# Will this change to a Trainium2 kernel pass its check?

The kernel runs 3 model parts in a row (sana, mpt1b, qwenmoe) on the 8 cores of one Trainium2 chip. It is written with Tile and Bass and kept as a source tree under src/, which a build step joins into one file. The check builds it, runs it in the instruction-level simulator with the race detector on, and compares the outputs with a reference. The source before the change passes.

## The change

~~~diff
--- /dev/null
+++ b/src/probe.py
@@ -0,0 +1,38 @@
+from src.common.kit import BF, P
+def buffers():
+    return {
+        "pr.src": ("c", 0, (P, 1024), BF),
+        "pr.d1": ("ring", 0, (P, 8, 1024), BF),
+        "pr.d2": ("ring", 49152, (P, 8, 1024), BF),
+    }
+def run(k):
+    nc, b = k.nc, k.buf
+    nc.vector.memset(b["pr.src"][:], 1.0).then_inc(k.sem("pr.v"), 1)
+    nc.gpsimd.wait_ge(k.sem("pr.v"), 1)
+    n = 0
+    base = 0
+    def send(dst, src, i, **kw):
+        nc.gpsimd.remote_dma_broadcast_einops(dst, src, remote_sem=k.sem(f"pr{i}"), local_sem=k.sem("pr.sent"), **kw)
+    flat1, flat2 = b["pr.d1"][:].rearrange("p r f -> p (r f)"), b["pr.d2"][:].rearrange("p r f -> p (r f)")
+    i = 0
+    sent = 0
+    for name in "ABCDEF":
+        for rep in range(4 if name in "AB" else 2):
+            d = (flat1, flat2)[rep % 2]
+            if name == "A":
+                send(d[:, 0:2048].rearrange("p (r f) -> p r f", r=8), b["pr.src"][:, 0:256], i, repeat="R p f -> S p R f")
+            if name == "B":
+                send(d[:, 0:2048].rearrange("p (r f) -> p r f", r=8), b["pr.src"][:, 0:256], i, repeat="R (a p) f -> S (R p) a f", sizes=dict(a=8))
+            if name == "C":
+                send(d[:, 0:4096].rearrange("p (r f) -> p r f", r=8), b["pr.src"][:, 0:512], i, repeat="R p f -> S p R f")
+            if name == "D":
+                send(d.rearrange("p (r f) -> p r f", r=8), b["pr.src"][:], i, repeat="R p f -> S p R f")
+            if name == "E":
+                send(d[:, 0:4096].rearrange("p (r f) -> p r f", r=8), b["pr.src"][:, 0:512], i, repeat="R (a p) f -> S (R p) a f", sizes=dict(a=8))
+            if name == "F":
+                send(d.rearrange("p (r f) -> p r f", r=8), b["pr.src"][:], i, repeat="R (a p) f -> S (R p) a f", sizes=dict(a=8))
+            sent += 16
+            nc.gpsimd.wait_ge(k.sem(f"pr{i}"), 16)
+            i += 1
+    nc.gpsimd.wait_ge(k.sem("pr.sent"), sent)
+
--- a/src/schedule.py
+++ b/src/schedule.py
@@ -3,6 +3,7 @@
 from src.common.arena import open_arena, place
 from src.common.kit import Kit, P
 from src.common.section import section
+from src import probe
 from src.mpt1b import alibi, attend, qkv
 from src.mpt1b import config as mpt
 from src.mpt1b import down as m_down
@@ -56,6 +57,9 @@
             qwen_mix(k)
         store_rows(k, 1, 2, k.buf["m.y1_2"])
         k.nc.sync.dma_start(out=outs[2][:, :], in_=k.buf["q.y2"][:].rearrange("t r c -> t (r c)"))
+        place(k, probe.buffers())
+        with section(k, "probe"):
+            probe.run(k)
 def sana_loads(k, loads):
     exchange.open_doors(k)
     ln_in.load(k, 0)
~~~

## Review

The diff adds src/probe.py, which sends broadcasts into two ring tiles at the end of the program. The first question is what schedule.py does before and after the insertion point, and which sections and buffers precede it.

~~~text
$ cat -n src/schedule.py | sed -n '1,80p'
1	from contextlib import ExitStack
2	from src.common import acts, consts, exchange, stream
3	from src.common.arena import open_arena, place
4	from src.common.kit import Kit, P
5	from src.common.section import section
6	from src.mpt1b import alibi, attend, qkv
7	from src.mpt1b import config as mpt
8	from src.mpt1b import down as m_down
9	from src.mpt1b import ln_in as m_ln_in
10	from src.mpt1b import ln_mid as m_ln_mid
11	from src.mpt1b import out as m_out
12	from src.mpt1b import plan as m_plan
13	from src.mpt1b import up as m_up
14	from src.qwenmoe import attend as q_attend
15	from src.qwenmoe import keys
16	from src.qwenmoe import out as q_out
17	from src.qwenmoe import plan as q_plan
18	from src.qwenmoe import project as q_project
19	from src.sana import down, ln_in, ln_mid, mix, out, plan, project, state, up
20	SANA_SENDS = 1 + 4 * 8
21	MPT_SENDS = 3 * 3
22	TAIL_SENDS = 3 * 2 + 1
23	def store_rows(k, out, t, name):
24	    k.nc.sync.dma_start(out=k.outs[out][t * P : (t + 1) * P, :], in_=name.rearrange("p r c -> p (r c)"))
25	def run(tc, ins, outs):
26	    with ExitStack() as stack:
27	        k = Kit(tc, ins, outs)
28	        open_arena(stack, k)
29	        consts.tables(k)
30	        alibi.table(k)
31	        keys.table(k)
32	        for buffers in (consts.BUFFERS, plan.BUFFERS, m_plan.BUFFERS, m_plan.MLP_BUFFERS, q_plan.EARLY_BUFFERS, q_plan.BUFFERS):
33	            place(k, buffers)
34	        first = plan.loads(k)
35	        m_first, m_ups, m_downs = m_plan.loads(k)
36	        q_keys, q_first, q_last = q_plan.loads(k)
37	        stream.place_loads(k, [*first, *m_first, *q_keys, *m_ups, *m_downs, *q_first, *q_last])
38	        with section(k, "rows"):
39	            sana_loads(k, [*first, *m_first])
40	            sana(k)
41	            for i in range(3):
42	                m_ln_in.keep_residual(k, i)
43	            stream.issue(k, [*q_keys, *m_ups, *m_downs[0:2]])
44	            mpt_attention(k)
45	            m_up.wait_input(k, k.nc.sync)
46	            stream.issue(k, [*m_downs[2:4], *q_first])
47	        with section(k, "mlp"):
48	            mpt_mlp(k)
49	        for t in range(4):
50	            store_rows(k, 0, t, k.buf["y0"][:, t])
51	        with section(k, "tokens"):
52	            qwen_scores(k, q_last)
53	        for i in range(2):
54	            store_rows(k, 1, i, k.buf[f"m.y1_{i}"])
55	        with section(k, "decode"):
56	            qwen_mix(k)
57	        store_rows(k, 1, 2, k.buf["m.y1_2"])
58	        k.nc.sync.dma_start(out=outs[2][:, :], in_=k.buf["q.y2"][:].rearrange("t r c -> t (r c)"))
59	def sana_loads(k, loads):
60	    exchange.open_doors(k)
61	    ln_in.load(k, 0)
62	    ln_in.load(k, 1)
63	    k.core = k.nc.sync.partition_id()
64	    k.head0 = plan.first_column(k.nc.sync, k.core)
65	    stream.issue(k, loads[0:2])
66	    project.load_head_rows(k)
67	    ln_in.load(k, 2)
68	    ln_in.load(k, 3)
69	    stream.issue(k, loads[2:3])
70	    out.load(k)
71	    stream.issue(k, loads[3:])
72	    consts.load(k)
73	    project.load_column_rows(k)
74	    alibi.load(k)
75	    keys.load(k)
76	def sana(k):
77	    acts.use(k, acts.LOG_EXP)
78	    state.clear(k)
79	    ln_mid.clear(k)
80	    up.clear(k)
~~~

The probe section is written after the last output stores, which follow the decode section, and place is called just before it. The next question is how src/common/arena.py places the regions "c" and "ring", and what bounds and sharing it enforces.

~~~text
$ cat -n src/common/arena.py | sed -n '1,80p'
1	from concourse import mybir
2	from src.common.kit import F32, P
3	BASE = 16_512
4	REGIONS = {"ring": 103_680, "a": 18_432, "b": 18_432, "c": 17_920, "keep": 18_432, "work": 35_904}
5	ACC, FLIP, SIDE = (0, 1, 2, 3), (4, 5, 6), 7
6	def start_of(region):
7	    names = list(REGIONS)
8	    return BASE + sum(REGIONS[n] for n in names[: names.index(region)])
9	def open_arena(stack, k):
10	    nc = k.nc
11	    assert nc.sbuf_base <= BASE, nc.sbuf_base
12	    slab = nc.sbuf_tensor("arena", [P, BASE + sum(REGIONS.values()) - nc.sbuf_base], mybir.dt.uint8)
13	    stack.enter_context(slab)
14	    for b in range(8):
15	        k.buf[f"bank{b}"] = stack.enter_context(nc.psum_tensor(f"bank{b}", [P, 512], F32))
16	    k.full = [k.sem(f"full{b}") for b in range(8)]
17	    k.free = [k.sem(f"free{b}") for b in range(8)]
18	def place(k, buffers):
19	    for name, (region, offset, shape, dtype) in buffers.items():
20	        size = dtype_size(dtype)
21	        for n in shape[1:]:
22	            size *= n
23	        assert offset % 32 == 0 and offset + size <= REGIONS[region], (name, offset, size)
24	        k.buf[name] = k.nc.alloc_sbuf_tensor_at(name, list(shape), dtype, offset=start_of(region) + offset)
25	def dtype_size(dtype):
26	    return 4 if dtype == F32 else 2
~~~

The placement helper checks that an offset is a multiple of 32 and that the buffer ends within its region, and has no check for overlaps; pr.d1 takes ring bytes 0 to 16384 and pr.d2 49152 to 65536. The hazards are stale ring or c owners, missing cross-core readiness, arrival counts of 16, 19 new semaphores, and reuse of pr.d1 and pr.d2. Which buffers in src lie in those regions?

~~~text
$ grep -rnE '"(ring|c)",|'"'"'ring'"'"'|alloc_sbuf' src
src/qwenmoe/plan.py:14:    "q.z": ("ring", TAIL, (ROWS, 2048), BF),
src/qwenmoe/plan.py:15:    "q.h": ("ring", TAIL + 4096, (P, CHUNKS, ROWS), BF),
src/sana/plan.py:11:    "x": ("c", 0, (P, TILES, DIM), BF),
src/sana/plan.py:16:    "y0": ("c", 0, (P, TILES, 8, COLS), BF),
src/common/arena.py:24:        k.buf[name] = k.nc.alloc_sbuf_tensor_at(name, list(shape), dtype, offset=start_of(region) + offset)
src/common/stream.py:6:    return ("ring", WIDE * j)
src/common/stream.py:8:    return ("ring", NARROW * j)
src/common/stream.py:11:        k.buf[name] = k.nc.alloc_sbuf_tensor_at(name, [P, *shape], BF, offset=start_of(region) + offset)
~~~

y0 lies at c offset 0 and is stored to DRAM at schedule.py line 50; the pr.src memset overlaps it. Streams and q.z, q.h use the ring. What does the rest of schedule.py do on gpsimd and with the ring, through the decode section?

~~~text
$ cat -n src/schedule.py | sed -n '150,215p'
150	    for i in range(3):
151	        m_ln_mid.normalize(k, i)
152	        m_ln_mid.turn(k, i)
153	    for g in range(8):
154	        keys.turn(k, g)
155	    for g in range(5, 8):
156	        m = 46 + g
157	        k.nc.gpsimd.wait_ge(k.free[4 + m % 3], m // 3 + 1)
158	    for t in range(4):
159	        k.nc.gpsimd.wait_ge(exchange.arrival(k, "y0", t), 16)
160	    k.nc.gpsimd.wait_ge(k.sem("sent"), 16 * (SANA_SENDS + MPT_SENDS))
161	def mpt_mlp(k):
162	    acts.use(k, acts.GELU)
163	    for i in range(2):
164	        for g in range(2):
165	            m_up.step(k, i, g)
166	        if i:
167	            m_down.reduce(k, 0)
168	        for g in range(2):
169	            m_up.turn(k, i, g)
170	        m_down.step(k, i, 0)
171	        m_down.step(k, i, 1)
172	        if i:
173	            acts.use(k, acts.LOG_EXP)
174	            q_project.load(k)
175	            q_project.norm(k)
176	        m_down.step(k, i, 2)
177	        m_down.step(k, i, 3)
178	        m_down.scatter(k, i)
179	def qwen_scores(k, loads):
180	    q_project.project(k)
181	    q_project.rotate(k)
182	    acts.use(k, acts.GELU)
183	    m_up.step(k, 2, 0)
184	    q_attend.score(k)
185	    m_down.reduce(k, 1)
186	    m_up.step(k, 2, 1)
187	    stream.issue(k, loads)
188	    q_attend.top(k)
189	    m_up.turn(k, 2, 0)
190	    m_up.turn(k, 2, 1)
191	    acts.use(k, acts.LOG_EXP)
192	    q_attend.soften(k)
193	    for c in range(4):
194	        m_down.step(k, 2, c)
195	    m_down.scatter(k, 2)
196	    for i in range(2):
197	        k.nc.gpsimd.wait_ge(exchange.arrival(k, "y1", i), 16)
198	def qwen_mix(k):
199	    q_attend.mix(k)
200	    m_down.reduce(k, 2)
201	    q_attend.send(k)
202	    q_out.step(k)
203	    k.nc.gpsimd.wait_ge(exchange.arrival(k, "y1", 2), 16)
204	    k.nc.gpsimd.wait_ge(k.sem("sent"), 16 * (SANA_SENDS + MPT_SENDS + TAIL_SENDS + 2))
~~~

This read asks which other q tiles have an offset, in src/qwenmoe/plan.py.

~~~text
$ cat -n src/qwenmoe/plan.py | sed -n '1,70p'
1	from src.common.kit import BF, F32, P
2	from src.common.stream import TAIL, narrow
3	from src.mpt1b import config as mpt
4	from src.qwenmoe.config import CHUNKS, COLS, EXTRA, PAST, ROWS, TOKENS
5	from src.sana import config as sana
6	CORE = ("core_a", "core_b", "hbm")
7	SHARDS = {
8	    "qwenmoe_w_q": (None, CORE), "qwenmoe_w_k": (None, CORE), "qwenmoe_w_v": (None, CORE), "qwenmoe_w_o": (None, CORE),
9	    "qwenmoe_b_q": (CORE,), "qwenmoe_b_k": (CORE,), "qwenmoe_b_v": (CORE,),
10	    "qwenmoe_k_past": (None, CORE, None, None), "qwenmoe_v_past": (None, CORE, None, None),
11	}
12	EARLY_BUFFERS = {"q.delta": ("keep", 17504, (P, TOKENS, TOKENS), BF)}
13	BUFFERS = {
14	    "q.z": ("ring", TAIL, (ROWS, 2048), BF),
15	    "q.h": ("ring", TAIL + 4096, (P, CHUNKS, ROWS), BF),
16	    "q.qk": ("keep", 1408, (TOKENS, 4, 2, 64), F32),
17	    "q.v": ("keep", 3456, (TOKENS, COLS), F32),
18	    "q.c": ("keep", 4832, (TOKENS, 4, 2, 64), F32),
19	    "q.s": ("work", 10240, (TOKENS, 4, 2, 64), F32),
20	    "q.rot": ("work", 8192, (TOKENS, 4, 2, 64), F32),
21	    "q.qb": ("keep", 11552, (TOKENS, COLS), BF),
22	    "q.qm": ("work", 22880, (P, 2, TOKENS, TOKENS), BF),
23	    "q.sc": ("a", 12288, (TOKENS, 2, EXTRA), F32),
24	    "q.p": ("a", 14368, (TOKENS, 2, EXTRA), F32),
25	    "q.pb": ("a", 16448, (TOKENS, 2, PAST), BF),
26	    "q.res": ("b", 12928, (TOKENS, COLS), BF),
27	    "q.ss": ("b", 13952, (ROWS, 1), F32),
28	    "q.ln": ("b", 13984, (ROWS, 1), F32),
29	    "q.root": ("b", 14016, (ROWS, 1), F32),
30	    "q.top": ("b", 14048, (TOKENS, 2), F32),
31	    "q.sum": ("b", 14080, (TOKENS, 2), F32),
32	    "q.inv": ("b", 14112, (TOKENS, 2), F32),
33	    "q.pn": ("b", 14144, (TOKENS, 2), F32),
34	    "q.brow": ("b", 14208, (1, 3 * COLS), BF),
35	    "q.cos": ("b", 15744, (TOKENS, 64), BF),
36	    "q.sin": ("b", 15872, (TOKENS, 64), BF),
37	    "q.prod": ("b", 16000, (TOKENS, 2, 128), F32),
38	    "q.pm": ("work", 0, (P, 4, TOKENS, TOKENS), BF),
39	    "q.mx": ("work", 2048, (TOKENS, COLS), BF),
40	    "q.mixO": ("work", 2560, (P, 32), BF),
41	    "q.ys": ("work", 3136, (TOKENS, COLS), BF),
42	    "q.y2": ("work", 3648, (TOKENS, 8, COLS), BF),
43	    "q.mixT": ("keep", 10144, (P, 8, 32), BF),
44	}
45	def _chunks(source):
46	    return lambda slot: [(slot[:, :, :], source.rearrange("(c p) n -> p c n", p=P))]
47	def _cache(source):
48	    return lambda slot: [(slot[:, :, :], source.rearrange("b h (p s) e -> p (b h) (s e)", p=P))]
49	def _cache_loads(k, which, places, after):
50	    past = k.ins[f"qwenmoe_{which}_past"]
51	    name = which.upper()
52	    return [(f"q.{name}{j}", places[j], (16, 256), _cache(past[8 * j : 8 * j + 8]), after[j]) for j in range(2)]
53	def loads(k):
54	    i, square = k.ins, (CHUNKS, COLS)
55	    keys = _cache_loads(k, "k", (narrow(0), narrow(1)), (sana.KV + 6, sana.KV + 7))
56	    places = {"q": (narrow(10), mpt.QKV[2] + 1), "k": (narrow(11), mpt.OUT[2]), "v": (("work", 0), mpt.ATTEND[2] + 1)}
57	    first = [(f"q.w{n}", at, square, _chunks(i[f"qwenmoe_w_{n}"][:, :]), after) for n, (at, after) in places.items()]
58	    values = _cache_loads(k, "v", (narrow(3), narrow(4)), (mpt.UP[2][1], mpt.UP[2][1]))
59	    last = [("q.wo", narrow(2), square, _chunks(i["qwenmoe_w_o"][:, :]), mpt.UP[2][1])]
60	    return keys, first, values + last
~~~

Of the qwenmoe loads, q.wv is placed in region work and the others in narrow slots, whose size was not printed. This read asks for those sizes and how loads into the ring are issued, in src/common/stream.py.

~~~text
$ cat -n src/common/stream.py | sed -n '1,60p'
1	from src.common.arena import start_of
2	from src.common.kit import BF, P
3	WIDE, NARROW = 10_368, 8_192
4	TAIL = 12 * NARROW
5	def wide(j):
6	    return ("ring", WIDE * j)
7	def narrow(j):
8	    return ("ring", NARROW * j)
9	def place_loads(k, loads):
10	    for name, (region, offset), shape, _, _ in loads:
11	        k.buf[name] = k.nc.alloc_sbuf_tensor_at(name, [P, *shape], BF, offset=start_of(region) + offset)
12	def filled(k, name):
13	    return k.sem(f"filled.{name}")
14	def issue(k, loads):
15	    sp = k.nc.sync
16	    for name, _, _, parts, after in loads:
17	        if after is not None:
18	            sp.wait_ge(k.full[after % 4], after // 4 + 1)
19	        for slot_part, source in parts(k.buf[name]):
20	            sp.dma_start(out=slot_part, in_=source).then_inc(filled(k, name), 16)
~~~

The decode section calls q_out.step, in src/qwenmoe/out.py. This read asks which engines read the ring last there and what waits close the section.

~~~text
$ cat -n src/qwenmoe/out.py | sed -n '1,50p'
1	from src.common.exchange import arrival, gather_rows
2	from src.common.kit import ALU
3	from src.common.pe import chain
4	from src.common.stream import filled
5	from src.qwenmoe.config import CHUNKS, COLS, OUT, TOKENS
6	def step(k):
7	    nc, b, n = k.nc, k.buf, OUT
8	    nc.tensor.wait_ge(filled(k, "q.wo"), 16)
9	    nc.tensor.wait_ge(arrival(k, "qmix", 0), 16)
10	    nc.tensor.wait_ge(k.free[n % 4], n // 4)
11	    acc = k.bank[n % 4][0:TOKENS, 0:COLS]
12	    mixed = b["q.mixT"][:].rearrange("p r (h t) -> p (r h) t", h=2)
13	    chain(nc, acc, [(mixed[:, c, :], b["q.wo"][:, c, :]) for c in range(CHUNKS)]).then_inc(k.full[n % 4], 1)
14	    nc.vector.wait_ge(k.sem("q.res"), 16)
15	    nc.vector.wait_ge(k.full[n % 4], n // 4 + 1)
16	    nc.vector.tensor_tensor(b["q.ys"][:], acc, b["q.res"][:], op=ALU.add).then_inc(k.free[n % 4], 1)
17	    nc.gpsimd.wait_ge(k.free[n % 4], n // 4 + 1)
18	    gather_rows(k, b["q.y2"][:], b["q.ys"][:], arrival(k, "y2", 0))
19	    nc.gpsimd.wait_ge(arrival(k, "y2", 0), 16)
~~~

q.y2 arrivals are waited at out.py line 19, before the probe. The semaphore count in use is not known. Which pages in docs speak of remote broadcast ordering, arrival counts or limits on semaphores?

~~~text
$ grep -rnE 'remote_dma|remote_sem|SWDGE ring|semaphores? (limit|pool|are|left)|256 sem|descriptor ring' docs
(library or docs, not printed)
~~~

The grep in docs pointed to 02-tile.md lines 87 and 171, on other cores' writes and on the reset of remote rings. What rules for critical sections and placed tensors stand around them?

~~~text
$ cat -n docs/trainium-docs/programming-models/02-tile.md | sed -n '140,200p'
(library or docs, not printed)
~~~

By 02-tile.md, in a section with done= Tile holds a body instruction back until the preceding work on the tensors that it uses is done. By line 154, tensors that alloc_sbuf_tensor_at placed on shared bytes under different names count as aliases, except a tensor with a self-built SBTensorHandle; where code beyond the body meets the body, accesses to aliases are ordered as if they overlapped in one tensor. If section() passes done=, this covers the y0 store before the pr.src memset. The ring owners between 49152 and 65536 include MPT loads whose places are not yet seen. This read asks which slots src/mpt1b/plan.py gives to up and down loads and how many loads exist.

~~~text
$ cat -n src/mpt1b/plan.py | sed -n '1,80p'
1	from src.common.kit import BF, F32, P
2	from src.common.stream import narrow
3	from src.mpt1b.config import CHUNKS, COLS, DIM, MID, QKV, TILES
4	from src.sana import config as sana
5	CORE = ("core_a", "core_b", "hbm")
6	SHARDS = {
7	    "mpt1b_w_q": (None, CORE), "mpt1b_w_k": (None, CORE), "mpt1b_w_v": (None, CORE), "mpt1b_w_o": (None, CORE),
8	    "mpt1b_g_m": (CORE,), "mpt1b_w_up": (None, CORE), "mpt1b_w_down": (CORE, None), "mpt1b_slope": (CORE,),
9	}
10	BUFFERS = {
11	    "m.h": ("a", 0, (P, TILES, CHUNKS, P), BF),
12	    "m.mixT": ("b", 4608, (P, TILES, CHUNKS, P), BF),
13	    "m.h2T": ("a", 0, (P, TILES, CHUNKS, P), BF),
14	    "m.res": ("keep", 4832, (P, TILES, COLS), BF),
15	    "m.x1": ("keep", 7072, (P, TILES, COLS), F32),
16	    "m.alibi": ("keep", 13120, (P, 2, 384), F32),
17	    "m.slope": ("keep", 16192, (P, 2), BF),
18	    "m.neg": ("keep", 17472, (P, 2), F32),
19	    "mmidst": ("keep", 16224, (P, TILES, 1, 6), F32),
20	    "mmidgot": ("keep", 16320, (P, TILES, 8, 6), F32),
21	    "mlnst": ("keep", 16896, (P, TILES, 4, 6), F32),
22	    "mlnmv": ("keep", 17184, (P, TILES, 2), F32),
23	    "mlntmp": ("keep", 17216, (P, TILES), F32),
24	    "mlnr": ("keep", 17248, (P, TILES), F32),
25	    "mmidmv": ("keep", 17280, (P, TILES, 2), F32),
26	    "mmidtmp": ("keep", 17312, (P, TILES), F32),
27	    "mmidr": ("keep", 17344, (P, TILES), F32),
28	    "m.max": ("keep", 17376, (P, 6), F32),
29	    "m.sum": ("keep", 17408, (P, 6), F32),
30	    "m.inv": ("keep", 17440, (P, 6), F32),
31	    "m.qkT": ("work", 0, (P, 4, TILES * P), BF),
32	    "m.v": ("work", 3072, (P, TILES, COLS), BF),
33	    "m.s": ("work", 4608, (P, 2, 384), F32),
34	    "m.p": ("work", 7680, (P, 2, 384), BF),
35	    "m.pT": ("work", 9216, (P, 2, 384), BF),
36	    "m.mixO": ("work", 10976, (P, TILES, COLS), BF),
37	    "m.zs": ("work", 14048, (P, 2, COLS), BF),
38	    "m.h2O": ("work", 15200, (P, TILES, COLS), BF),
39	    "m.z": ("work", 24736, (P, 2, DIM), BF),
40	    "m.gap": ("work", 24736, (P, 2, 384), F32),
41	    "m.qk": ("work", 32928, (P, 2, 512), BF),
42	}
43	MLP_BUFFERS = {
44	    "m.part": ("b", 0, (P, TILES, DIM), BF),
45	    "m.got": ("work", 24736, (P, 2, 8, COLS), BF),
46	    "m.y1_0": ("a", 0, (P, 8, COLS), BF),
47	    "m.y1_1": ("a", 4096, (P, 8, COLS), BF),
48	    "m.ys": ("work", 12512, (P, TILES, COLS), BF),
49	    "m.hid": ("work", 32928, (P, 2, 512), BF),
50	    "m.hidT": ("work", 16736, (P, TILES, 8, P), BF),
51	    "m.total": ("keep", 13120, (P, 2, COLS), F32),
52	    "m.y1_2": ("a", 8192, (P, 8, COLS), BF),
53	}
54	def _chunks(source):
55	    return lambda slot: [(slot[:, :, :], source.rearrange("(c p) n -> p c n", p=P))]
56	def loads(k):
57	    i, square, w = k.ins, (CHUNKS, COLS), k.ins["mpt1b_w_up"]
58	    first = [(f"m.w{n}", narrow(8 + j), square, _chunks(i[f"mpt1b_w_{n}"][:, :]), None) for j, n in enumerate("qkvo")]
59	    free = (sana.QUERY + 3, sana.OUT + 3, sana.OUT + 3, sana.UP + 3)
60	    up = [(f"m.up{j}", narrow(2 + j), (4, MID), _chunks(w[512 * j : 512 * (j + 1), :]), free[j]) for j in range(4)]
61	    w = i["mpt1b_w_down"]
62	    free = (sana.DOWN + 3, sana.DOWN + 3, QKV[2], QKV[2])
63	    down = [(f"m.down{j}", narrow(6 + j), (2, DIM), _chunks(w[COLS * j : COLS * (j + 1), :]), free[j]) for j in range(4)]
64	    return first, up, down
~~~

MPT plan lines 60 and 63 put m.up0 to m.up3 in narrow slots 2 to 5 and m.down0, m.down1 in slots 6 and 7, under pr.d2. The keys q.K0 and q.K1 occupy slots 0 and 1 under pr.d1 by line 55 of src/qwenmoe/plan.py. The next hazard is the last use of slots 0, 1, 6 and 7, where pr.d1 and pr.d2 lie. Which lines access q.K, m.down and the other loads?

~~~text
$ grep -rnE 'q\.K|q\.V|m\.down|q\.w\{|"q\.w|m\.up\{|"\[f"|q\.\{' src
src/mpt1b/down.py:11:            nc.tensor.wait_ge(filled(k, f"m.down{j}"), 16)
src/mpt1b/down.py:16:        pairs = [(b["m.hidT"][:, i, r, :], b[f"m.down{r // 2}"][:, r % 2, cols]) for r in range(4 * g, 4 * g + 4)]
src/mpt1b/plan.py:60:    up = [(f"m.up{j}", narrow(2 + j), (4, MID), _chunks(w[512 * j : 512 * (j + 1), :]), free[j]) for j in range(4)]
src/mpt1b/plan.py:63:    down = [(f"m.down{j}", narrow(6 + j), (2, DIM), _chunks(w[COLS * j : COLS * (j + 1), :]), free[j]) for j in range(4)]
src/mpt1b/up.py:12:            nc.tensor.wait_ge(filled(k, f"m.up{j}"), 16)
src/mpt1b/up.py:14:    pairs = [(b["m.h2T"][:, i, c, :], b[f"m.up{c // 4}"][:, c % 4, 512 * g : 512 * (g + 1)]) for c in range(CHUNKS)]
src/qwenmoe/project.py:42:            nc.tensor.wait_ge(filled(k, "q.w" + name), 16)
src/qwenmoe/project.py:43:            pairs = [(b["q.h"][:, c, 1:ROWS:2], b["q.w" + name][:, c, :]) for c in range(CHUNKS)]
src/qwenmoe/plan.py:52:    return [(f"q.{name}{j}", places[j], (16, 256), _cache(past[8 * j : 8 * j + 8]), after[j]) for j in range(2)]
src/qwenmoe/plan.py:57:    first = [(f"q.w{n}", at, square, _chunks(i[f"qwenmoe_w_{n}"][:, :]), after) for n, (at, after) in places.items()]
src/qwenmoe/plan.py:59:    last = [("q.wo", narrow(2), square, _chunks(i["qwenmoe_w_o"][:, :]), mpt.UP[2][1])]
src/qwenmoe/attend.py:25:        pairs = [(b["q.qm"][:, h, s, :], b[f"q.K{s // 8}"][:, 2 * (s % 8) + h, :]) for s in range(TOKENS)]
src/qwenmoe/attend.py:66:        nc.tensor.wait_ge(filled(k, f"q.V{j}"), 16)
src/qwenmoe/attend.py:70:            (b["q.pm"][:, 2 * h + s, t, :], b[f"q.V{t // 8}"][:, 2 * (t % 8) + h, P * s : P * (s + 1)])
src/qwenmoe/out.py:8:    nc.tensor.wait_ge(filled(k, "q.wo"), 16)
src/qwenmoe/out.py:13:    chain(nc, acc, [(mixed[:, c, :], b["q.wo"][:, c, :]) for c in range(CHUNKS)]).then_inc(k.full[n % 4], 1)
src/qwenmoe/keys.py:13:    m, slot = KEYS + g, f"q.K{g // 4}"
~~~

The MPT down loads are placed at plan.py line 63. This read asks which engine reads them in src/mpt1b/down.py.

~~~text
$ cat -n src/mpt1b/down.py | sed -n '1,50p'
1	from src.common.exchange import arrival, gather_rows, return_credit, scatter_columns
2	from src.common.kit import ALU, AX
3	from src.common.pe import chain
4	from src.common.stream import filled
5	from src.mpt1b.config import DOWN, F_UP
6	def step(k, i, c):
7	    nc, b, n = k.nc, k.buf, DOWN[i][c]
8	    cols = slice(512 * c, 512 * (c + 1))
9	    if i == 0 and c == 0:
10	        for j in range(4):
11	            nc.tensor.wait_ge(filled(k, f"m.down{j}"), 16)
12	    nc.tensor.wait_ge(k.free[n % 4], n // 4)
13	    for g in range(2):
14	        m = F_UP[i] + g
15	        nc.tensor.wait_ge(k.free[4 + m % 3], m // 3 + 1)
16	        pairs = [(b["m.hidT"][:, i, r, :], b[f"m.down{r // 2}"][:, r % 2, cols]) for r in range(4 * g, 4 * g + 4)]
17	        last = chain(nc, k.bank[n % 4][:, :], pairs, first=g == 0, close=g == 1)
18	    last.then_inc(k.full[n % 4], 1)
19	    out = b["m.part"][:, i, cols]
20	    engine = nc.vector if c % 2 else nc.scalar
21	    copy = nc.vector.tensor_copy if c % 2 else nc.scalar.copy
22	    engine.wait_ge(k.full[n % 4], n // 4 + 1)
23	    copy(out, k.bank[n % 4][:, :]).then_inc(k.free[n % 4], 1)
24	def scatter(k, i):
25	    nc, b = k.nc, k.buf
26	    for n in DOWN[i]:
27	        nc.gpsimd.wait_ge(k.free[n % 4], n // 4 + 1)
28	    if i == 2:
29	        nc.gpsimd.wait_ge(k.sem("m.credit"), 16)
30	    scatter_columns(k, b["m.got"][:, i % 2], b["m.part"][:, i, :], arrival(k, "mpart", i))
31	def reduce(k, i):
32	    nc, b, v = k.nc, k.buf, k.sem("red_v")
33	    x1 = b["m.x1"][:, i, :]
34	    nc.vector.wait_ge(arrival(k, "mpart", i), 16)
35	    total = b["m.total"][:, i % 2, :]
36	    nc.vector.tensor_reduce(total, b["m.got"][:, i % 2].rearrange("p r f -> p f r"), AX.X, ALU.add).then_inc(v, 1)
37	    nc.vector.wait_ge(v, 2 * i + 1)
38	    nc.vector.tensor_tensor(b["m.ys"][:, i, :], total, x1, op=ALU.add).then_inc(v, 1)
39	    if i == 0:
40	        nc.gpsimd.wait_ge(v, 1)
41	        return_credit(k, "m.credit")
42	    nc.gpsimd.wait_ge(v, 2 * i + 2)
43	    gather_rows(k, b[f"m.y1_{i}"][:], b["m.ys"][:, i, :], arrival(k, "y1", i))
~~~

down.py lines 8 to 18 show tensor-engine readers in the slots under pr.d2. Open are the descriptor limit, the semaphore pool, pattern encoding and the import in the build step. Does the changed kernel pass the check?

## Verdict

1. The change appends a section that memsets pr.src in region c and makes 16 broadcasts into pr.d1 and pr.d2 in the ring.
2. Before it, c offset 0 held x and y0. The y0 store is schedule.py line 50. If the section has done=, the memset waits for that store; gpsimd waits on pr.v before sending.
3. Remote ring writes: pr.d1 covers slots 0 and 1 (q.K), pr.d2 slots 6 and 7 (m.down0, m.down1). down.py lines 8-18 read m.down on the tensor engine, ahead of the chain in out.py line 13. attend.py line 25 lists the q.K pairs; their engine is likely tensor. out.py lines 14-19 carry that chain through vector to the gpsimd send and the y2 wait of 16, likely all eight cores, so a peer cannot write earlier.
4. Reuse of a destination: the repetitions alternate pr.d1 and pr.d2 across all letters, since each letter has an even number. A core reaches send i+2 after pr(i+1) arrived from all cores, and each of them sent it after its own pr(i) wait, so send i has landed everywhere.
5. Counts: each pr semaphore has one round, and pr.sent is separate from sent, so no other increments meet the waits.
6. Open: descriptor limit per block, 19 more semaphores, encoding with a=8, older sana loads in the ring, and the build step on the import. No printed line shows a failure; refusal weighs most, and a pass is likelier.

Forecast: passes.

## The check

~~~text
tile_stack_sana_mpt1b_qwenmoe.py: 42 modules, 1532 lines
Relative error of output 0 in the simulator: 2.832e-03
Relative error of output 1 in the simulator: 4.246e-03
Relative error of output 2 in the simulator: 5.215e-03
1 passed
~~~

## What the pass rests on

The changed kernel passed, so the verdict held. The reasoning in step 4 of the verdict makes the per-send wait the order between sends of different cores into one destination. Does the race detector object when these 16 waits all stand after the last send, with counts unchanged?

The wait for pr{i} behind each send in src/probe.py is what orders one core's writes into a peer's pr.d1 or pr.d2 against another core's writes there. Layout A gives each sender a column range on all partitions, layout B gives it 16 partitions with all 2048 columns of that send, so the two meet. With the waits moved behind the last send, core X can send the first B while core Z's third A is still landing in pr.d1 of core Y. The run should end with the race detector's RaceCondition on two remote writes.

~~~diff
--- a/src/probe.py
+++ b/src/probe.py
@@ -32,7 +32,8 @@
             if name == "F":
                 send(d.rearrange("p (r f) -> p r f", r=8), b["pr.src"][:], i, repeat="R (a p) f -> S (R p) a f", sizes=dict(a=8))
             sent += 16
-            nc.gpsimd.wait_ge(k.sem(f"pr{i}"), 16)
             i += 1
+    for j in range(i):
+        nc.gpsimd.wait_ge(k.sem(f"pr{j}"), 16)
     nc.gpsimd.wait_ge(k.sem("pr.sent"), sent)
 
~~~

Data race: the build should succeed, and the simulator should stop with RaceCondition between remote writes of two cores into pr.d1 or pr.d2, likely an A send against a B send.

~~~text
tile_stack_sana_mpt1b_qwenmoe.py: 42 modules, 1533 lines
E   concourse.bass_interp.WorkerRaceCondition: Worker process crashed during simulation: 1 (exit code 1), 2 (exit code 1), 3 (exit code 1), 4 (exit code 1), 5 (exit code 1), 6 (exit code 1), 8 (exit code 1)
E   Worker 1 raised bass_rust.RaceCondition: Multi-core race on timed_kernel/pr.d1_2927: prior op issued by core 3, current op issued by core 3 (detected on core 0)
E   WRITE(timed_kernel/pr.d1_2927) without proper synchronization with prior op WRITE(timed_kernel/pr.d1_2927) that updates pr0 to 2, but this WRITE only waited on pr0 >= 0.
E   Prior Instruction I-2933 :  PL RemoteDMABroadcastHostgenTriggerAnt wait:S[DMAHW0_88]>=16 out=[dt.bfloat16@timed_kernel/pr.d1_2927_set:[[8192, 128], [1, 2048]]] in=[dt.bfloat16@timed_kernel/pr.src_2926_set:[[1024, 128], [1, 256]]] contiguous_bytes=512 remote_sem=231 remote_sem_name=pr0 local_sem_update=SyncUpdate(sync_type='semaphore', id=232, ant_name='pr.sent', update_mode='sem-add-imm', update_value=16, update_reg=None) src_stride_d=0 src_stride_i=262144 src_stride_j=0 dst_stride_s=512 dst_stride_i=262144 dst_stride_j=0 dim_i=128 dim_j=1 dst_shared=False cce=0 cce_dtype=0 replica_group_size=8 port_peer_only=False  layer=timed_kernel
E   Current Instruction I-2935 :  PL RemoteDMABroadcastHostgenTriggerAnt out=[dt.bfloat16@timed_kernel/pr.d1_2927_set:[[8192, 128], [1, 2048]]] in=[dt.bfloat16@timed_kernel/pr.src_2926_set:[[1024, 128], [1, 256]]] contiguous_bytes=512 remote_sem=234 remote_sem_name=pr2 local_sem_update=SyncUpdate(sync_type='semaphore', id=232, ant_name='pr.sent', update_mode='sem-add-imm', update_value=16, update_reg=None) src_stride_d=0 src_stride_i=262144 src_stride_j=0 dst_stride_s=512 dst_stride_i=262144 dst_stride_j=0 dim_i=128 dim_j=1 dst_shared=False cce=0 cce_dtype=0 replica_group_size=8 port_peer_only=False  layer=timed_kernel
E   Prior WRITE AP: PhysicalAccessPattern(ap=[[8192, 128], [1, 256]], offset=768, dtype=dt.bfloat16, dynamic_ap_info=None, memref='timed_kernel/pr.d1_2927', memsetref='timed_kernel/pr.d1_2927_set', shape_register=None, bass_ap=None)
E   Current WRITE AP: PhysicalAccessPattern(ap=[[8192, 128], [1, 256]], offset=768, dtype=dt.bfloat16, dynamic_ap_info=None, memref='timed_kernel/pr.d1_2927', memsetref='timed_kernel/pr.d1_2927_set', shape_register=None, bass_ap=None)
E   Shadow view of prior WRITE:1648
E   Shadow view of current WRITE:1648
E   Prior Instruction Traceback:
E     File "test_sim_stack_sana_mpt1b_qwenmoe.py", line 1161, in test_tile_stack_sana_mpt1b_qwenmoe
E       _rtest()
E     File "test_sim_stack_sana_mpt1b_qwenmoe.py", line 867, in test_tile_stack_sana_mpt1b_qwenmoe
E       _ret = tile_stack_sana_mpt1b_qwenmoe_kernel(tc, ins, outs)
E     File "src/main.py:8, in tile_stack_sana_mpt1b_qwenmoe_kernel
E       schedule__run(tc, ins, outs)
E     File "src/schedule.py:62, in schedule__run
E       probe__run(k)
E     File "src/probe.py:23, in probe__run
E       send(d[:, 0:2048].rearrange("p (r f) -> p r f", r=8), b["pr.src"][:, 0:256], i, repeat="R p f -> S p R f")
E     File "src/probe.py:15, in send
E       nc.gpsimd.remote_dma_broadcast_einops(dst, src, remote_sem=k.sem(f"pr{i}"), local_sem=k.sem("pr.sent"), **kw)
E     File "concourse/bass.py", line 830, in remote_dma_broadcast_einops
E   Current Instruction Traceback:
E     File "test_sim_stack_sana_mpt1b_qwenmoe.py", line 1161, in test_tile_stack_sana_mpt1b_qwenmoe
E       _rtest()
E     File "test_sim_stack_sana_mpt1b_qwenmoe.py", line 867, in test_tile_stack_sana_mpt1b_qwenmoe
E       _ret = tile_stack_sana_mpt1b_qwenmoe_kernel(tc, ins, outs)
E     File "src/main.py:8, in tile_stack_sana_mpt1b_qwenmoe_kernel
E       schedule__run(tc, ins, outs)
E     File "src/schedule.py:62, in schedule__run
E       probe__run(k)
E     File "src/probe.py:23, in probe__run
E       send(d[:, 0:2048].rearrange("p (r f) -> p r f", r=8), b["pr.src"][:, 0:256], i, repeat="R p f -> S p R f")
E     File "src/probe.py:15, in send
E       nc.gpsimd.remote_dma_broadcast_einops(dst, src, remote_sem=k.sem(f"pr{i}"), local_sem=k.sem("pr.sent"), **kw)
E     File "concourse/bass.py", line 830, in remote_dma_broadcast_einops
E   (The other workers' errors are in this exception's `raised`, and on stderr.)
1 failed
~~~

## Why

In src/probe.py the sends alternate between pr.d1 and pr.d2, and gpsimd waits for pr{i} to reach 16 behind each one. A core's third send, again into pr.d1, thus follows pr1 arrivals that each core sent after its own pr0 wait, so the first write has landed. With the sixteen waits behind the last send, the run ended in RaceCondition on pr.d1. The runs do not isolate the alternation.

The forecast was a race between writes of two cores; the printed one was between core 3's own first and third A sends, detected on core 0.

In these runs, rewriting a peer's pr.d1 failed with the waits behind the last send, and held where gpsimd first waited on a semaphore that peers signalled after the earlier arrival.

Read before the verdict: src/schedule.py:1-80, src/common/arena.py:1-80, src/schedule.py:150-215, src/qwenmoe/plan.py:1-70, src/common/stream.py:1-60, src/qwenmoe/out.py:1-50, docs/trainium-docs/programming-models/02-tile.md:140-200, src/mpt1b/plan.py:1-80, src/mpt1b/down.py:1-50.
